# Will this change to a Trainium2 kernel pass its check?

The kernel runs 3 model parts in a row (fnetl, yuan, dsdec) on the 8 cores of one Trainium2 chip. It is written with Tile and Bass and kept as a source tree under src/, which a build step joins into one file. The check builds it, runs it in the instruction-level simulator with the race detector on, and compares the outputs with a reference. The source before the change passes.

## The change

~~~diff
--- a/src/common/constants.py
+++ b/src/common/constants.py
@@ -1,5 +1,5 @@
 import numpy as np
-from concourse import mybir
+from concourse import bass, mybir
 from src.common.stream import Load
 COPY = mybir.ActivationFunctionType.Copy
 IDENT, TURN_Y, TURN_D, CAUSAL, BLOCKS = 0, 128, 256, 384, 512
@@ -24,6 +24,11 @@
     for b in range(3):
         t[32 * b : 32 * b + 32, BLOCKS + b] = 1.0
     return t
+def own_mask(kit, row):
+    last = np.zeros((8 * 128, 1), np.float32)
+    last[7 * 128 :] = 1.0
+    table = kit.nc.inline_tensor(last, name="last_core")
+    return Load("MASK", kit.arena["MASK"], kit.arena["MASK"][:], table[bass.ds(row, 128), :])
 def vec(kit, name, first=0, count=None):
     at, blocks = VECTORS[name]
     return kit.arena["VECB"][:, at + first : at + first + (blocks if count is None else count)]
--- a/src/common/evacuate.py
+++ b/src/common/evacuate.py
@@ -1,5 +1,5 @@
 from src.common import fold
-def by_receiver(kit, s, blocks, banks, product, *, per_part, tokens):
+def by_receiver(kit, s, blocks, banks, product, *, per_part, tokens, after_part=None):
     nc, a, pe = kit.nc, kit.arena, kit.pe
     left = []
     for m in range(blocks):
@@ -17,4 +17,6 @@
         if m % per_part == per_part - 1:
             s.ends(kit.act, a[f"OUT{m // per_part}"])
             s.ends(kit.dve, a[f"OUT{m // per_part}"])
+            if after_part:
+                after_part(m // per_part)
 
--- a/src/common/exchange.py
+++ b/src/common/exchange.py
@@ -1,34 +1,41 @@
+from typing import NamedTuple
 from concourse import mybir
 from concourse.libnrt import PhysicalAddress, get_dma_mask_from_physical, logical_to_physical_core_id
 CORES = [list(range(8))]
 ARMS = 128
+class Part(NamedTuple):
+    src: object
+    dst: object
+    form: dict
+    slot: object = None
+def gather(src, dst):
+    return Part(src, dst, dict(repeat="R p f -> S p R f"))
+def scatter(src, dst):
+    return Part(src, dst, dict(rearrange="R p S f -> S p R f"))
+def to_root(src, dst, slot):
+    return Part(src, dst, {}, slot)
 class Exchange:
     def __init__(self, tc):
         self.tc = tc
-    def _send(self, parts, root=None, **form):
-        outs = [dst for _, dst in parts] + ([root[1]] if root else [])
+    def send(self, *parts):
+        outs = [part.dst for part in parts]
         with self.tc.collective(replica_groups=CORES, shared_outs=outs, sems=len(outs)) as cc:
-            steps = [
-                cc.remote_dma_broadcast_einops(dst, src, remote_sem=arrived, **form) for (src, dst), arrived in zip(parts, cc.sems)
-            ]
-            if root:
-                self._to_root(cc, cc.sems[len(parts)], *root)
-            for (_, dst), arrived, step in zip(parts, cc.sems, steps):
-                cc.wait_inc(arrived, step, acquire=[dst])
+            waits = []
+            for part, arrived in zip(parts, cc.sems):
+                if part.slot:
+                    self._to_root(cc, arrived, part)
+                else:
+                    waits.append((part, arrived, cc.remote_dma_broadcast_einops(part.dst, part.src, remote_sem=arrived, **part.form)))
+            for part, arrived, step in waits:
+                cc.wait_inc(arrived, step, acquire=[part.dst])
         self.tc.no_sync_barrier()
-    def gather(self, *parts, root=None, pattern="R p f -> S p R f"):
-        self._send(parts, root, repeat=pattern)
-    def scatter(self, *parts, root=None, pattern="R p S f -> S p R f"):
-        self._send(parts, root, rearrange=pattern)
-    def to_root(self, *root):
-        self._send((), root)
-    def _to_root(self, cc, arrived, src, dst, slot):
+    def _to_root(self, cc, arrived, part):
         for arm in self.tc.SwitchCoreId([mybir.EngineType.Pool], n=ARMS):
             rank, root = place_of(arm)
             engines = get_dma_mask_from_physical(int(arm), root.phys)
-            cc.remote_dma(slot(rank), src, remote_sem=arrived, pid=root.pnc, routing_id=root.rid, dma_engine_mask=engines)
+            cc.remote_dma(part.slot(rank), part.src, remote_sem=arrived, pid=root.pnc, routing_id=root.rid, dma_engine_mask=engines)
             if rank == 0:
-                cc.wait_inc(arrived, sum(masks_to_root(arm)), acquire=[dst])
+                cc.wait_inc(arrived, sum(masks_to_root(arm)), acquire=[part.dst])
     def on_root(self, engines):
         for arm in self.tc.SwitchCoreId(engines, n=ARMS):
             if place_of(arm)[0] == 0:
--- a/src/common/plan.py
+++ b/src/common/plan.py
@@ -7,20 +7,18 @@
     "C": 24576,
     "D": 16384,
     "F": 27648,
-    "H": 14336,
+    "H": 12288,
     "OUT": 10240,
     "IN": 10240,
     "W1": 2560,
-    "W2": 2560,
-    "W3": 1280,
-    "W4": 1280,
+    "W2": 6144,
     "W6": 4864,
     "W7": 1280,
     "W8": 1280,
     "W9": 1664,
     "W11": 4096,
     "W12": 768,
-    "W13": 3328,
+    "W13": 2304,
 }
 PLACES = {
     "CB": ("K", 0, (128, 640), bf),
@@ -38,6 +36,7 @@
     "LNR": ("K", 4320, (128, 160), f32),
     "GCR": ("K", 4960, (3, 512), bf),
     "QP": ("K", 5984, (128, 5, 3, 32), bf),
+    "MASK": ("K", 7488, (128, 1), f32),
     "ZERO": ("K", 6976, (128, 256), bf),
     "X": ("A", 0, (128, 5, 1024), bf),
     "CD": ("A", 10240, (128, 8, 1024), bf),
@@ -57,9 +56,9 @@
     "FOLD": ("H", 0, (128, 4, 256), bf),
     "VS": ("W1", 0, (128, 8, 80), f32),
     "CV": ("W2", 0, (128, 8, 80), f32),
-    "SQ": ("W3", 0, (128, 8, 80), bf),
-    "X1B0": ("W4", 0, (128, 4, 80), bf),
-    "X1B1": ("W4", 640, (128, 4, 80), bf),
+    "SQ": ("W2", 2560, (128, 8, 80), bf),
+    "X1B0": ("W2", 3840, (128, 4, 80), bf),
+    "X1B1": ("W2", 4480, (128, 4, 80), bf),
     "VB": ("W7", 0, (128, 8, 80), bf),
     "Y0T": ("W8", 0, (128, 8, 80), bf),
     "Y0G": ("F", 0, (80, 8, 1024), bf),
@@ -85,14 +84,15 @@
     "MIX": ("D", 14336, (128, 2, 320), bf),
     "X2": ("W1", 0, (128, 16, 40), f32),
     "HT": ("W2", 0, (128, 16, 40), f32),
-    "SQ2": ("W3", 0, (128, 16, 40), bf),
-    "H2T0": ("W4", 0, (128, 8, 40), bf),
-    "H2T1": ("W4", 640, (128, 8, 40), bf),
+    "SQ2": ("W2", 2560, (128, 16, 40), bf),
+    "H2T0": ("W2", 3840, (128, 8, 40), bf),
+    "H2T1": ("W2", 4480, (128, 8, 40), bf),
     "HID": ("W6", 0, (128, 6, 320), bf),
     "SG": ("W9", 0, (128, 2, 320), bf),
     "Y1T": ("W8", 0, (128, 16, 40), bf),
     "Y1R": ("W11", 0, (128, 2048), bf),
-    "Y1X": ("W12", 0, (128, 16, 24), bf),
+    "XM": ("W11", 0, (128, 16, 24), bf),
+    "P24": ("W7", 0, (128, 2, 8, 24), bf),
     "WG3": ("A", 0, (128, 16, 684), bf),
     "WU3": ("A", 21888, (128, 16, 684), bf),
     "LATT": ("B", 0, (128, 4, 3, 1024), bf),
@@ -103,22 +103,25 @@
     "ROT": ("F", 24576, (128, 3, 8, 64), bf),
     "WUK": ("H", 0, (128, 4, 256), bf),
     "WUV": ("H", 2048, (128, 4, 256), bf),
-    "WUKT": ("H", 4096, (128, 2, 512), bf),
-    "WO3": ("H", 6144, (128, 2, 2048), bf),
-    "GX": ("IN", 0, (128, 8, 384), bf),
+    "WUKT": ("B", 30720, (128, 2, 512), bf),
+    "WO3": ("H", 4096, (128, 2, 2048), bf),
+    "GX0": ("W2", 0, (128, 8, 192), bf),
+    "GX1": ("W2", 3072, (128, 8, 192), bf),
+    "X3T": ("W12", 0, (128, 16, 24), bf),
     "GO": ("OUT", 0, (128, 8, 384), bf),
     "X4": ("W1", 0, (128, 16, 24), f32),
     "HT3": ("W2", 0, (128, 16, 24), f32),
     "DR": ("W2", 0, (128, 576), f32),
-    "SQ3": ("W3", 0, (128, 16, 24), bf),
-    "H3T": ("W4", 0, (128, 16, 24), bf),
+    "SQ3": ("W2", 2560, (128, 16, 24), bf),
+    "H3T": ("W2", 3840, (128, 16, 24), bf),
     "PR": ("W6", 0, (128, 1040), bf),
     "PRT": ("W6", 2080, (128, 9, 96), bf),
     "CTX": ("W6", 3808, (128, 512), bf),
     "OS": ("W7", 0, (128, 16, 24), bf),
     "Y2T": ("W8", 0, (128, 16, 24), bf),
     "SG3": ("W9", 0, (128, 6, 24), f32),
-    "FS": ("W9", 576, (128, 16, 24), bf),
+    "FS0": ("W9", 576, (128, 8, 24), bf),
+    "FS1": ("W9", 960, (128, 8, 24), bf),
     "HID3": ("W9", 1344, (128, 6, 24), bf),
     "Y2R": ("W11", 0, (128, 2048), bf),
     "QS": ("W13", 0, (128, 8, 36), bf),
@@ -129,6 +132,6 @@
     "MX3": ("W13", 2112, (128, 2, 24), bf),
     "LNT": ("W13", 2208, (128, 5, 3), bf),
     "PD": ("W13", 2240, (128, 3), bf),
-    "LNB": ("W13", 2272, (128, 512), bf),
+    "LNB": ("D", 14592, (128, 512), bf),
 }
 
--- a/src/dsdec/config.py
+++ b/src/dsdec/config.py
@@ -7,7 +7,6 @@
 HID = 5472 // 8
 FT = [(128 * m, min(128, HID - 128 * m)) for m in range(6)]
 SCALE = 0.072168784
-LAST = 7
 ROW = 36
 ALL = ("core_a", "core_b", "hbm")
 SPEC = {
--- /dev/null
+++ b/src/dsdec/stage_enter.py
@@ -0,0 +1,21 @@
+from src.dsdec.config import KD
+def run(kit):
+    nc, a, pe, act, dve = kit.nc, kit.arena, kit.pe, kit.act, kit.dve
+    with kit.section("dsdec_enter") as s:
+        half = KD // 2
+        for part in range(2):
+            total = a.bank(part, 192)
+            for r in range(8):
+                ins = nc.tensor.matmul(total, a["CB"][:, :128], a[f"GX{part}"][:, r, :], start=r == 0, stop=r == 7)
+            line, engine = (act, nc.scalar) if part else (dve, nc.vector)
+            copy = nc.scalar.copy if part else nc.vector.tensor_copy
+            pe.hold(engine, pe.tick(ins))
+            s.ends(pe, a[f"GX{part}"])
+            x = a["X3T"][:, half * part : half * part + half, :]
+            line.tick(copy(x, total.rearrange("p (m t) -> p m t", m=half)))
+            s.ends(line, a["X3T"])
+        kit.stream.feed(20, after=(pe, pe.n))
+        s.last()
+        s.ends(pe, a["CB"])
+        s.ends_all(pe, act, dve)
+
--- a/src/dsdec/stage_ffn.py
+++ b/src/dsdec/stage_ffn.py
@@ -1,15 +1,14 @@
 from concourse import mybir
 from src.common.layout import cols, zero_tail
 from src.dsdec import small_norm
-from src.dsdec.config import B, FT, KD, LAST
+from src.dsdec.config import B, FT, KD
 ACTF, MULT = mybir.ActivationFunctionType, mybir.AluOpType.mult
 def run(kit):
     nc, a, pe, act, dve = kit.nc, kit.arena, kit.pe, kit.act, kit.dve
     with kit.section("dsdec_ffn") as s:
         ident, total = a["CB"][:, :128], a.bank(0, KD * B)
-        pe.tick(nc.tensor.matmul(total, ident, a["GX"][:, LAST, :], start=True, stop=False))
-        s.ends(pe, a["GX"])
-        kit.warm(s, 4, 4)
+        nc.tensor.matmul(total, ident, a["X3T"][:], start=True, stop=False)
+        kit.warm(s, 5, 4)
         dve.tick(zero_tail(nc.vector, a["HID3"]))
         for r in range(8):
             ins = nc.tensor.matmul(total, ident, a["GO"][:, r, :], start=False, stop=r == 7)
@@ -36,16 +35,21 @@
             gated = act.tick(nc.scalar.activation(a["SG3"][rows, m, :], gate[rows, m, :], ACTF.Silu))
             act.hold(nc.vector, gated)
             made = dve.tick(nc.vector.tensor_tensor(a["HID3"][rows, m, :], a["SG3"][rows, m, :], up[rows, m, :], MULT))
+        s.ends(pe, a["H3T"])
         dve.hold(nc.tensor, made)
-        out = a.bank(3, KD * B).rearrange("p (m t) -> p m t", m=KD)
-        for m in range(KD):
-            for k in range(len(FT)):
-                ins = nc.tensor.matmul(out[:, m, :], a["WDN"][:, k, cols(m)], a["HID3"][:, k, :], start=k == 0, stop=k == len(FT) - 1)
-        pe.hold(nc.scalar, pe.tick(ins))
-        act.tick(nc.scalar.copy(a["FS"][:], out))
-        s.ends(act, a["FS"])
+        for part in range(2):
+            out = a.bank(3 + part, KD // 2 * B).rearrange("p (m t) -> p m t", m=KD // 2)
+            for m in range(KD // 2):
+                for k in range(len(FT)):
+                    w = a["WDN"][:, k, cols(KD // 2 * part + m)]
+                    ins = nc.tensor.matmul(out[:, m, :], w, a["HID3"][:, k, :], start=k == 0, stop=k == len(FT) - 1)
+            line, engine = (act, nc.scalar) if part else (dve, nc.vector)
+            copy = nc.scalar.copy if part else nc.vector.tensor_copy
+            pe.hold(engine, pe.tick(ins))
+            line.tick(copy(a[f"FS{part}"][:], out))
+            s.ends(line, a[f"FS{part}"])
         s.last()
-        s.ends(pe, *a.get("GO", "CB", "SQ3", "ONES_B", "H3T", "WG3", "WU3", "HID3", "WDN"))
+        s.ends(pe, *a.get("X3T", "GO", "CB", "SQ3", "ONES_B", "WG3", "WU3", "HID3", "WDN"))
         s.ends(act, *a.get("SQ3", "LNR", "EPS", "SG3"))
         s.ends(dve, *a.get("X4", "HT3", "H3T", "LNR", "VECB", "SG3", "HID3"))
         s.ends_all(pe, act, dve)
--- a/src/dsdec/stage_finish.py
+++ b/src/dsdec/stage_finish.py
@@ -4,15 +4,16 @@
 def run(kit):
     nc, a, pe, act, dve = kit.nc, kit.arena, kit.pe, kit.act, kit.dve
     with kit.section("dsdec_finish") as s:
-        total = a.bank(0, KD * B)
         kit.warm(s, 4, 4)
-        for r in range(8):
-            ins = nc.tensor.matmul(total, a["CB"][:, :128], a["GX"][:, r, :], start=r == 0, stop=r == 7)
-        pe.hold(nc.vector, pe.tick(ins))
-        n = dve.tick(nc.vector.tensor_tensor(a["Y2T"][:], total.rearrange("p (m t) -> p m t", m=KD), a["X4"][:], ADD))
+        for part in range(2):
+            total, m = a.bank(part, 192), slice(KD // 2 * part, KD // 2 * part + KD // 2)
+            for r in range(8):
+                ins = nc.tensor.matmul(total, a["CB"][:, :128], a[f"GX{part}"][:, r, :], start=r == 0, stop=r == 7)
+            pe.hold(nc.vector, pe.tick(ins))
+            n = dve.tick(nc.vector.tensor_tensor(a["Y2T"][:, m, :], total.rearrange("p (m t) -> p m t", m=KD // 2), a["X4"][:, m, :], ADD))
         dve.hold(nc.tensor, n)
         for half in range(2):
-            rows = a.bank(1 + half, 1024, rows=B, dtype=BF)
+            rows = a.bank(2 + half, 1024, rows=B, dtype=BF)
             for j in range(8):
                 ins = nc.tensor.transpose(rows[:, 128 * j : 128 * j + 128], a["Y2T"][:, 8 * half + j, :], a["CB"][:, :128])
             line, engine = (dve, nc.vector) if half else (act, nc.scalar)
@@ -22,7 +23,7 @@
         s.ends(act, a["Y2R"])
         s.ends(dve, a["Y2R"])
         s.last()
-        s.ends(pe, *a.get("GX", "CB", "Y2T"))
+        s.ends(pe, *a.get("GX0", "GX1", "CB", "Y2T"))
         s.ends(dve, *a.get("X4", "Y2T"))
         s.ends_all(pe, act, dve)
 
--- a/src/dsdec/stage_queries.py
+++ b/src/dsdec/stage_queries.py
@@ -1,6 +1,6 @@
 from concourse import mybir
 from src.dsdec import small_norm
-from src.dsdec.config import B, DOWN, KC, KD, LAST, SCALE
+from src.dsdec.config import B, DOWN, KC, KD, SCALE
 ACTF = mybir.ActivationFunctionType
 def contract(kit, out, weights, first, count, moving):
     for k in range(KD):
@@ -11,14 +11,13 @@
 def run(kit):
     nc, a, pe, act, dve = kit.nc, kit.arena, kit.pe, kit.act, kit.dve
     with kit.section("dsdec_queries") as s:
-        x3, h = a["GX"][:, LAST, :].rearrange("p (m t) -> p m t", m=KD), a["H3T"]
+        x3, h = a["X3T"][:], a["H3T"]
         squared = act.tick(nc.scalar.activation(a["SQ3"][:], x3, ACTF.Square))
         dve.hold(nc.tensor, small_norm.run(kit, x3, "dsdec_g_a", a.bank(7, B), squared=squared))
         heads = a.bank(0, 4 * B).rearrange("p (j t) -> p j t", j=4)
         for j, (first, count) in enumerate(((0, 128), (192, 128), (128, 64), (320, 64))):
             ins = contract(kit, heads[:count, j, :], a["WQ3"], first, count, h)
         pe.hold(nc.scalar, pe.tick(ins))
-        kit.stream.feed(20, after=(pe, 1))
         nc.scalar.copy(a["QB"][:, 0:2, :], heads[:, 0:2, :])
         raw = act.tick(nc.scalar.copy(a["QB"][:64, 2:4, :], heads[:64, 2:4, :]))
         down = a.bank(1, B, rows=DOWN)
@@ -44,7 +43,7 @@
         s.ends(dve, a["QS"])
         s.last()
         s.ends(pe, *a.get("SQ3", "ONES_B", "H3T", "WQ3", "WKV", "WUKT", "QB", "M3"))
-        s.ends(act, *a.get("GX", "SQ3", "LNR", "EPS", "QB"))
-        s.ends(dve, *a.get("GX", "HT3", "H3T", "LNR", "VECB"))
+        s.ends(act, *a.get("X3T", "SQ3", "LNR", "EPS", "QB"))
+        s.ends(dve, *a.get("X3T", "HT3", "H3T", "LNR", "VECB"))
         s.ends_all(pe, act, dve)
 
--- a/src/fnetl/stage_rows.py
+++ b/src/fnetl/stage_rows.py
@@ -5,11 +5,12 @@
 from src.fnetl import dft
 from src.fnetl.config import ROWS
 MULT = mybir.AluOpType.mult
-def run(kit, row):
+def run(kit, rank):
     nc, a, pe, act, dve = kit.nc, kit.arena, kit.pe, kit.act, kit.dve
     with kit.section("fnetl_rows") as s:
-        own = kit.ins["fnetl_x"][bass.ds(row, ROWS), :]
-        constants.start_tables(kit, nc.scalar, [Load("XO", a["XO"], a["XO"][:ROWS, :], own)])
+        own = kit.ins["fnetl_x"][bass.ds(rank * ROWS, ROWS), :]
+        mask = constants.own_mask(kit, rank * 128)
+        constants.start_tables(kit, nc.scalar, [Load("XO", a["XO"], a["XO"][:ROWS, :], own), mask])
         kit.stream.feed(until="WK")
         nc.scalar.preload_act_table_set(norm.TABLES)
         identity = constants.cast_tables(kit)
--- a/src/schedule.py
+++ b/src/schedule.py
@@ -1,8 +1,9 @@
 from concourse import mybir
+from src.common.exchange import gather, scatter, to_root
 from src.common.kit import Kit
 from src.dsdec import config as dsdec_config
 from src.dsdec import loads as dsdec_loads
-from src.dsdec import stage_attend, stage_cache, stage_out, stage_queries
+from src.dsdec import stage_attend, stage_cache, stage_enter, stage_out, stage_queries
 from src.dsdec import stage_ffn as dsdec_ffn
 from src.dsdec import stage_finish as dsdec_finish
 from src.fnetl import config as fnetl_config
@@ -25,23 +26,21 @@
     dsdec(kit)
     assert not kit.stream.pending, kit.stream.pending[0].key
 def gather_halves(kit, name):
-    kit.exchange.gather(*((flat(kit.arena[f"{name}{part}"]), kit.arena[f"IN{part}"][:]) for part in range(2)))
+    kit.exchange.send(*(gather(flat(kit.arena[f"{name}{part}"]), kit.arena[f"IN{part}"][:]) for part in range(2)))
 def scatter_parts(kit):
-    kit.exchange.scatter(*((kit.arena[f"OUT{part}"][:], kit.arena[f"IN{part}"][:]) for part in range(2)))
+    kit.exchange.send(*(scatter(kit.arena[f"OUT{part}"][:], kit.arena[f"IN{part}"][:]) for part in range(2)))
 def store(kit, out, rows):
     for _ in kit.exchange.on_root([mybir.EngineType.SP]):
         kit.nc.sync.dma_start(out, rows, max_dma_last_dim=2048)
 def fnetl(kit):
-    row = kit.nc.scalar.partition_id() * fnetl_config.ROWS
-    stage_rows.run(kit, row)
+    stage_rows.run(kit, kit.nc.scalar.partition_id())
     gather_halves(kit, "X1B")
     stage_ffn.run(kit)
     scatter_parts(kit)
     stage_norm.run(kit)
 def yuan(kit):
-    a = kit.arena
-    rows = (a["Y0R"][:80, :], a["Y0G"][:], lambda r: a["Y0G"][:, r, :])
-    kit.exchange.gather((flat(a["ZN"]), a["GZ"][:]), root=rows)
+    a, send = kit.arena, kit.exchange.send
+    send(gather(flat(a["ZN"]), a["GZ"][:]), to_root(a["Y0R"][:80, :], a["Y0G"][:], lambda r: a["Y0G"][:, r, :]))
     prepare.turn_angles(kit, 0)
     stage_attention.run(kit)
     store(kit, kit.outs[0][:, :].rearrange("(r p) f -> p r f", r=8), a["Y0G"][:])
@@ -49,25 +48,26 @@
     yuan_norm.run(kit)
     gather_halves(kit, "H2T")
     yuan_ffn.run(kit)
-    scatter_parts(kit)
+    last_rows = [gather(a["P24"][:, part].rearrange("p m t -> p (m t)"), a[f"GX{part}"][:]) for part in range(2)]
+    rows = [scatter(a[f"OUT{part}"][:], a[f"IN{part}"][:]) for part in range(2)]
+    send(last_rows[0], rows[0], last_rows[1], rows[1])
+def dsdec(kit):
+    nc, a, send = kit.nc, kit.arena, kit.exchange.send
     stage_cache.prepare_weights(kit)
-    stage_finish.run(kit)
-def dsdec(kit):
-    nc, a, exchange = kit.nc, kit.arena, kit.exchange
-    exchange.gather((flat(a["Y1X"]), a["GX"][:]))
+    stage_enter.run(kit)
+    stage_queries.run(kit)
+    send(scatter(a["QS"][:], a["GQ"][:]))
     stage_cache.turn_sequence(kit, 1)
-    stage_queries.run(kit)
-    y1 = nc.dram_tensor("y1_rows", [320, 2048], mybir.dt.bfloat16)
-    rows = (a["Y1R"][:40, :], y1[:, :], lambda r: y1[40 * r : 40 * r + 40, :])
-    exchange.scatter((a["QS"][:], a["GQ"][:]), root=rows)
     stage_cache.turn_sequence(kit, 2)
     stage_attend.run(kit)
-    exchange.scatter((a["CS"][:], a["GC"][:]))
+    send(scatter(a["CS"][:], a["GC"][:]))
+    stage_finish.run(kit)
     stage_out.run(kit)
-    exchange.gather((flat(a["OS"]), a["GO"][:]))
+    y1 = nc.dram_tensor("y1_rows", [320, 2048], mybir.dt.bfloat16)
+    send(gather(flat(a["OS"]), a["GO"][:]), to_root(a["Y1R"][:40, :], y1[:, :], lambda r: y1[40 * r : 40 * r + 40, :]))
     dsdec_ffn.run(kit)
     store(kit, kit.outs[1][:, :], y1[:, :])
-    exchange.to_root(flat(a["FS"]), a["GX"][:], lambda r: a["GX"][:, r, :])
+    send(*(to_root(flat(a[f"FS{part}"]), a[f"GX{part}"][:], lambda r, part=part: a[f"GX{part}"][:, r, :]) for part in range(2)))
     dsdec_finish.run(kit)
     nc.sync.dma_start(kit.outs[2][:, :], a["Y2R"][:24, :])
 
--- a/src/yuan/config.py
+++ b/src/yuan/config.py
@@ -6,6 +6,7 @@
 HID = F // 8
 FT = [(128 * m, min(128, HID - 128 * m)) for m in range(6)]
 TT = [(0, 120), (120, 120), (240, 80)]
+LATE = 16
 SCALE = 0.088388348
 ALL = ("core_a", "core_b", "hbm")
 SPEC = {
--- a/src/yuan/stage_ffn.py
+++ b/src/yuan/stage_ffn.py
@@ -1,7 +1,7 @@
 from concourse import mybir
 from src.common import evacuate, norm
 from src.common.layout import cols, zero_tail
-from src.yuan.config import FT, KD, ROWS, T
+from src.yuan.config import FT, KD, LATE, ROWS, T
 SILU, MULT = mybir.ActivationFunctionType.Silu, mybir.AluOpType.mult
 BANKS = ((0, 1), (2, 3), (4, 5), (6, 7))
 def run(kit):
@@ -45,14 +45,20 @@
             for k in range(len(FT)):
                 if m == 0:
                     dve.hold(nc.tensor, made[k])
-                ins = nc.tensor.matmul(out, a["WDN"][:, k, cols(m)], a["HID"][:, k, :], start=k == 0, stop=k == len(FT) - 1)
-            return ins
+                nc.tensor.matmul(out, a["WDN"][:, k, cols(m)], a["HID"][:, k, :], start=k == 0, stop=False)
+            return nc.tensor.matmul(out[:, T - 24 :], a["CB"][:, :128], a["XM"][:, m, :], start=False, stop=True)
+        def last_rows(part):
+            act.hold(nc.vector)
+            dve.chain()
+            late = a[f"OUT{part}"][:, 7, :].rearrange("p (m t) -> p m t", m=8)[:, :, LATE:]
+            dve.tick(nc.vector.tensor_copy(a["P24"][:, part], late))
+            s.ends(dve, a["P24"])
         dve.hold(nc.tensor, made[2])
         kit.stream.hold(nc.tensor, "WDN")
-        evacuate.by_receiver(kit, s, KD, (4, 5, 6, 7, 0, 1, 2, 3), product, per_part=8, tokens=ROWS)
+        evacuate.by_receiver(kit, s, KD, (4, 5, 6, 7, 0, 1, 2, 3), product, per_part=8, tokens=ROWS, after_part=last_rows)
         s.last()
         s.ends(pool, a["HID"])
-        s.ends(pe, *a.get("HID", "WDN"))
+        s.ends(pe, *a.get("HID", "WDN", "XM", "CB"))
         s.ends(act, a["SG"])
         s.ends(dve, *a.get("SG", "HID"))
         s.ends_all(pe, act, dve)
--- a/src/yuan/stage_finish.py
+++ b/src/yuan/stage_finish.py
@@ -12,12 +12,7 @@
             line, engine = (act, nc.scalar) if part else (dve, nc.vector)
             copy = nc.scalar.copy if part else nc.vector.tensor_copy
             pe.hold(engine, full)
-            if part == 0:
-                kit.stream.feed(9, after=(pe, full))
             n = line.tick(copy(a["Y1T"][:, m, :], a.bank(part, 320).rearrange("p (m t) -> p m t", m=KZ)))
-            line.chain()
-            line.tick(copy(a["Y1X"][:, m, :], a["Y1T"][:, m, 16:40]))
-            s.ends(line, a["Y1X"])
             line.hold(nc.tensor, n)
             rows = a.bank(2 + part, 1024, rows=ROWS, dtype=mybir.dt.bfloat16)
             for j in range(KZ):
--- a/src/yuan/stage_norm.py
+++ b/src/yuan/stage_norm.py
@@ -1,7 +1,7 @@
 from concourse import mybir
 from src.common import fold, norm
 from src.common.constants import vec
-from src.yuan.config import D, KZ, ROWS
+from src.yuan.config import D, KZ, LATE, ROWS
 from src.yuan.enter import z_rows
 ACTF, ALU = mybir.ActivationFunctionType, mybir.AluOpType
 def run(kit):
@@ -33,9 +33,13 @@
             m, out = slice(KZ * part, KZ * part + KZ), a[f"H2T{part}"]
             dve.tick(nc.vector.tensor_tensor(out[:], a["HT"][:, m, :], norm.over(rate, KZ), ALU.mult))
             s.ends(dve, out)
+        late = a["X2"][:, :, LATE:]
+        dve.tick(nc.vector.tensor_scalar_mul(a["XM"][:], late, a["MASK"][:]))
+        dve.chain()
+        dve.tick(nc.vector.tensor_tensor(late, late, a["XM"][:], ALU.subtract))
         s.last()
         s.ends(pe, *a.get("Y0T", "SQ2", "ONES_B", "CB"))
         s.ends(act, *a.get("SQ2", "LNR", "EPS"))
-        s.ends(dve, *a.get("X2", "HT", "LNR", "VECB"))
+        s.ends(dve, *a.get("XM", "MASK", "X2", "HT", "LNR", "VECB"))
         s.ends_all(pe, act, dve)
 
~~~

## Review

No result has been printed yet; the diff moves tiles in src/common/plan.py, adds a stage and reorders exchanges. How does src/common/plan.py place the slots and tiles before the change, above all CB, K, W1 to W13, B, D and H?

~~~text
$ cat -n src/common/plan.py | sed -n '1,80p'
1	from concourse import mybir
2	bf, f32 = mybir.dt.bfloat16, mybir.dt.float32
3	REGIONS = {
4	    "K": 7552,
5	    "A": 44032,
6	    "B": 32768,
7	    "C": 24576,
8	    "D": 16384,
9	    "F": 27648,
10	    "H": 14336,
11	    "OUT": 10240,
12	    "IN": 10240,
13	    "W1": 2560,
14	    "W2": 2560,
15	    "W3": 1280,
16	    "W4": 1280,
17	    "W6": 4864,
18	    "W7": 1280,
19	    "W8": 1280,
20	    "W9": 1664,
21	    "W11": 4096,
22	    "W12": 768,
23	    "W13": 3328,
24	}
25	PLACES = {
26	    "CB": ("K", 0, (128, 640), bf),
27	    "ONES_B": ("K", 1280, (128, 128), bf),
28	    "IDF": ("K", 1536, (128, 128), f32),
29	    "VECB": ("K", 2048, (128, 108), bf),
30	    "YGA": ("K", 2272, (128, 16), f32),
31	    "EPS": ("K", 2336, (128, 1), f32),
32	    "TURN3": ("K", 2368, (128, 2), bf),
33	    "COS2": ("K", 2400, (128, 320), bf),
34	    "SIN2": ("K", 3040, (128, 320), bf),
35	    "M3": ("K", 3680, (128, 128), bf),
36	    "M3S": ("K", 3936, (128, 64), bf),
37	    "STAT": ("K", 4064, (128, 64), f32),
38	    "LNR": ("K", 4320, (128, 160), f32),
39	    "GCR": ("K", 4960, (3, 512), bf),
40	    "QP": ("K", 5984, (128, 5, 3, 32), bf),
41	    "ZERO": ("K", 6976, (128, 256), bf),
42	    "X": ("A", 0, (128, 5, 1024), bf),
43	    "CD": ("A", 10240, (128, 8, 1024), bf),
44	    "SD": ("A", 26624, (128, 8, 1024), bf),
45	    "CT": ("C", 0, (128, 2, 640), bf),
46	    "X1R": ("C", 0, (128, 8, 80), f32),
47	    "CTT": ("C", 2560, (128, 5, 160), bf),
48	    "PT": ("C", 4160, (128, 8, 2, 80), bf),
49	    "XO": ("C", 6720, (128, 1024), bf),
50	    "TABF": ("C", 8768, (128, 512), f32),
51	    "VECR": ("C", 10816, (128, 128), bf),
52	    "CSN": ("C", 11584, (128, 2, 3, 128), bf),
53	    "Y0R": ("C", 13120, (128, 1024), bf),
54	    "H1": ("C", 15360, (128, 4, 640), bf),
55	    "WU1": ("D", 0, (128, 8, 512), bf),
56	    "WD1": ("D", 8192, (128, 4, 1024), bf),
57	    "FOLD": ("H", 0, (128, 4, 256), bf),
58	    "VS": ("W1", 0, (128, 8, 80), f32),
59	    "CV": ("W2", 0, (128, 8, 80), f32),
60	    "SQ": ("W3", 0, (128, 8, 80), bf),
61	    "X1B0": ("W4", 0, (128, 4, 80), bf),
62	    "X1B1": ("W4", 640, (128, 4, 80), bf),
63	    "VB": ("W7", 0, (128, 8, 80), bf),
64	    "Y0T": ("W8", 0, (128, 8, 80), bf),
65	    "Y0G": ("F", 0, (80, 8, 1024), bf),
66	    "OUT0": ("OUT", 0, (128, 8, 320), bf),
67	    "OUT1": ("OUT", 5120, (128, 8, 320), bf),
68	    "IN0": ("IN", 0, (128, 8, 320), bf),
69	    "IN1": ("IN", 5120, (128, 8, 320), bf),
70	    "WG": ("A", 0, (128, 16, 688), bf),
71	    "WU": ("A", 22016, (128, 16, 688), bf),
72	    "WQ": ("B", 0, (128, 16, 256), bf),
73	    "WK": ("B", 8192, (128, 16, 256), bf),
74	    "WV": ("B", 16384, (128, 16, 256), bf),
75	    "WO": ("B", 24576, (128, 2, 2048), bf),
76	    "WDN": ("C", 0, (128, 6, 2048), bf),
77	    "ZN": ("W12", 0, (128, 8, 40), bf),
78	    "GZ": ("IN", 0, (128, 8, 320), bf),
79	    "GZC": ("IN", 5120, (128, 8, 320), bf),
80	    "PTT": ("D", 0, (128, 2, 3, 320), bf),
~~~

The rest of src/common/plan.py is needed as well. Which tiles lie in slots A, B, D, F, H and W1 to W13 in lines 81 to 133 before the change?

~~~text
$ cat -n src/common/plan.py | sed -n '81,133p'
81	    "V": ("D", 3840, (128, 3, 256), bf),
82	    "P": ("D", 5376, (128, 2, 3, 320), bf),
83	    "QK": ("D", 9216, (128, 4, 320), bf),
84	    "AB": ("D", 11776, (128, 2, 2, 320), bf),
85	    "MIX": ("D", 14336, (128, 2, 320), bf),
86	    "X2": ("W1", 0, (128, 16, 40), f32),
87	    "HT": ("W2", 0, (128, 16, 40), f32),
88	    "SQ2": ("W3", 0, (128, 16, 40), bf),
89	    "H2T0": ("W4", 0, (128, 8, 40), bf),
90	    "H2T1": ("W4", 640, (128, 8, 40), bf),
91	    "HID": ("W6", 0, (128, 6, 320), bf),
92	    "SG": ("W9", 0, (128, 2, 320), bf),
93	    "Y1T": ("W8", 0, (128, 16, 40), bf),
94	    "Y1R": ("W11", 0, (128, 2048), bf),
95	    "Y1X": ("W12", 0, (128, 16, 24), bf),
96	    "WG3": ("A", 0, (128, 16, 684), bf),
97	    "WU3": ("A", 21888, (128, 16, 684), bf),
98	    "LATT": ("B", 0, (128, 4, 3, 1024), bf),
99	    "ROTT": ("B", 24576, (128, 3, 1024), bf),
100	    "WQ3": ("D", 0, (128, 16, 384), bf),
101	    "WKV": ("D", 12288, (128, 16, 72), bf),
102	    "LAT": ("F", 0, (128, 3, 8, 512), bf),
103	    "ROT": ("F", 24576, (128, 3, 8, 64), bf),
104	    "WUK": ("H", 0, (128, 4, 256), bf),
105	    "WUV": ("H", 2048, (128, 4, 256), bf),
106	    "WUKT": ("H", 4096, (128, 2, 512), bf),
107	    "WO3": ("H", 6144, (128, 2, 2048), bf),
108	    "GX": ("IN", 0, (128, 8, 384), bf),
109	    "GO": ("OUT", 0, (128, 8, 384), bf),
110	    "X4": ("W1", 0, (128, 16, 24), f32),
111	    "HT3": ("W2", 0, (128, 16, 24), f32),
112	    "DR": ("W2", 0, (128, 576), f32),
113	    "SQ3": ("W3", 0, (128, 16, 24), bf),
114	    "H3T": ("W4", 0, (128, 16, 24), bf),
115	    "PR": ("W6", 0, (128, 1040), bf),
116	    "PRT": ("W6", 2080, (128, 9, 96), bf),
117	    "CTX": ("W6", 3808, (128, 512), bf),
118	    "OS": ("W7", 0, (128, 16, 24), bf),
119	    "Y2T": ("W8", 0, (128, 16, 24), bf),
120	    "SG3": ("W9", 0, (128, 6, 24), f32),
121	    "FS": ("W9", 576, (128, 16, 24), bf),
122	    "HID3": ("W9", 1344, (128, 6, 24), bf),
123	    "Y2R": ("W11", 0, (128, 2048), bf),
124	    "QS": ("W13", 0, (128, 8, 36), bf),
125	    "GQ": ("W13", 576, (128, 8, 36), bf),
126	    "CS": ("W13", 1152, (128, 8, 24), bf),
127	    "GC": ("W13", 1536, (128, 8, 24), bf),
128	    "QB": ("W13", 1920, (128, 4, 24), bf),
129	    "MX3": ("W13", 2112, (128, 2, 24), bf),
130	    "LNT": ("W13", 2208, (128, 5, 3), bf),
131	    "PD": ("W13", 2240, (128, 3), bf),
132	    "LNB": ("W13", 2272, (128, 512), bf),
133	}
~~~

Hazards to test: slot W2 shared by GX0 and GX1; stale GX0 and GX1 on cores other than the root; feeds. How does stream.feed in src/common/stream.py count its loads, and what does its after argument wait for?

~~~text
$ cat -n src/common/stream.py | sed -n '1,50p'
1	from collections import namedtuple
2	RING = 12
3	Load = namedtuple("Load", "key target dst src")
4	Ticket = namedtuple("Ticket", "section sem value")
5	def kilobytes(load):
6	    return load.dst.free_nbytes() / 1024
7	class Stream:
8	    def __init__(self, tc):
9	        self.nc = tc.nc
10	        self.sems = [tc.alloc_semaphore(f"stream_{i}") for i in range(RING)]
11	        self.counts = [0] * RING
12	        self.turn = 0
13	        self.section = None
14	        self.pending, self.tickets = [], {}
15	        self.side, self.side_count = tc.alloc_semaphore("stream_side"), 0
16	    def enter(self, section):
17	        self.section, self.counts, self.side_count = section, [0] * RING, 0
18	    def plan(self, *lists):
19	        for loads in lists:
20	            self.pending += loads
21	    def feed(self, size=None, *, until=None, after=None):
22	        if after:
23	            after[0].hold(self.nc.sync, after[1])
24	        if until:
25	            size = sum(map(kilobytes, self.pending[: 1 + max(i for i, x in enumerate(self.pending) if x.key == until)]))
26	        while self.pending and size >= kilobytes(self.pending[0]) - 0.01:
27	            load = self.pending.pop(0)
28	            size -= kilobytes(load)
29	            self.start(load)
30	    def aside(self, engine, loads):
31	        for load in loads:
32	            engine.dma_start(load.dst, load.src).then_inc(self.side, 16)
33	        self.side_count += 16 * len(loads)
34	        for load in loads:
35	            self.section.at(self.side, self.side_count, (load.target,))
36	            self.tickets[load.key] = [Ticket(self.section, self.side, self.side_count)]
37	    def start(self, load):
38	        engine = self.nc.sync
39	        i = self.turn % RING
40	        self.turn += 1
41	        if self.counts[i]:
42	            engine.wait_ge(self.sems[i], self.counts[i])
43	        engine.dma_start(load.dst, load.src).then_inc(self.sems[i], 16)
44	        self.counts[i] += 16
45	        self.section.at(self.sems[i], self.counts[i], (load.target,))
46	        self.tickets.setdefault(load.key, []).append(Ticket(self.section, self.sems[i], self.counts[i]))
47	    def hold(self, engine, *keys):
48	        for ticket in (t for key in keys for t in self.tickets[key]):
49	            if ticket.section is self.section:
50	                engine.wait_ge(ticket.sem, ticket.value)
~~~

stream.py shows feed takes whole loads within a size, that loads start on nc.sync and that after holds nc.sync. For the order of the feeds in the new stage, src/dsdec/loads.py decides: which tiles does it load and in which order?

~~~text
$ cat -n src/dsdec/loads.py | sed -n '1,30p'
1	from src.common import layout
2	from src.common.stream import Load
3	from src.dsdec.config import HID, KC, MINE, TILES
4	def cache(kit):
5	    a, ins, out = kit.arena, kit.ins, []
6	    for b in range(MINE):
7	        whole = ins["dsdec_lat_past"][b].rearrange("(p t) c -> p t c", t=TILES)
8	        out += [Load("LAT", a["LAT"], a["LAT"][:, b, t : t + 4], whole[:, t : t + 4]) for t in (0, 4)]
9	    rot = ins["dsdec_rot_past"][:, :, :].rearrange("b (p t) c -> p b t c", t=TILES)
10	    return out + [Load("ROT", a["ROT"], a["ROT"][:], rot)]
11	def angles(kit):
12	    t, out = kit.arena["TURN3"], []
13	    for c, name in enumerate(("dsdec_cos", "dsdec_sin")):
14	        out += [Load("TURN3", t, t[32 * h : 32 * h + 32, c : c + 1], kit.ins[name][:, :].rearrange("o e -> e o")) for h in range(2)]
15	    return out
16	def latent(kit, place, name):
17	    return Load(place, kit.arena[place], kit.arena[place][:], kit.ins[name][:, :, :].rearrange("(k p) h e -> p k (h e)", k=KC))
18	def plan(kit):
19	    a, ins, out = kit.arena, kit.ins, angles(kit) + cache(kit)
20	    out += [latent(kit, "WUK", "dsdec_w_uk"), latent(kit, "WUV", "dsdec_w_uv")]
21	    out += layout.load(kit, "WQ3", "dsdec_w_q") + layout.load(kit, "WKV", "dsdec_w_kv")
22	    out.append(Load("GCR", a["GCR"], a["GCR"][:, :], ins["dsdec_g_c"][:].unsqueeze(0).to_broadcast([3, 512])))
23	    src = ins["dsdec_w_o"]
24	    out += [Load("WO3", a["WO3"], a["WO3"][:, h, :], src[128 * h : 128 * h + 128, :]) for h in range(2)]
25	    gate, up = layout.load(kit, "WG3", "dsdec_w_gate", 2), layout.load(kit, "WU3", "dsdec_w_up", 2)
26	    for pair in zip(gate, up):
27	        out += pair
28	    wd, src = a["WDN"], ins["dsdec_w_down"]
29	    out += [Load("WD3", wd, wd[:, k, :], src[128 * k : 128 * k + 128, :]) for k in range(5)]
30	    return out + [Load("WD3", wd, wd[: HID - 640, 5, :], src[640:HID, :])]
~~~

plan.py placed HT3, SQ3 and H3T in W2, W3 and W4 before the change. Which engines write and read HT3 in src/dsdec/small_norm.py, and in which order?

~~~text
$ cat -n src/dsdec/small_norm.py | sed -n '1,14p'
1	from concourse import mybir
2	from src.common import norm
3	from src.common.constants import vec
4	from src.dsdec.config import B, D, KD
5	ACTF, ALU = mybir.ActivationFunctionType, mybir.AluOpType
6	def run(kit, src, gain, total, *, squared):
7	    nc, a, pe, act, dve = kit.nc, kit.arena, kit.pe, kit.act, kit.dve
8	    dve.tick(nc.vector.tensor_tensor(a["HT3"][:], src, norm.along(vec(kit, gain), B), ALU.mult))
9	    act.hold(nc.tensor, squared)
10	    pe.hold(nc.scalar, pe.tick(norm.column_sum(kit, total, a["SQ3"][:])))
11	    count, rate = norm.inverse_rms(kit, total, B, D)
12	    act.hold(nc.vector, count)
13	    dve.chain()
14	    return dve.tick(nc.vector.tensor_tensor(a["H3T"][:], a["HT3"][:], norm.over(rate, KD), ALU.mult))
~~~

Which lines of lib/concourse name an uninitialised read or what a nonfinite operand raises?

~~~text
$ grep -rnE '(TILE_ARENA|tile arena|_arena\b.*(alias|owner|bytes)|[Nn]on-?finite|NaNs? |uninitiali[sz]ed|owner of|not finite)' lib/concourse
(library or docs, not printed)
~~~

plan.py and small_norm.py show HT3 is written in f32 by the vector engine. For the end values of H3T, the tiles left in W2 and what other cores read, src/dsdec/stage_ffn.py decides: in which order do PE, act and dve touch GX, X4, H3T and HID3?

~~~text
$ cat -n src/dsdec/stage_ffn.py | sed -n '6,51p'
6	def run(kit):
7	    nc, a, pe, act, dve = kit.nc, kit.arena, kit.pe, kit.act, kit.dve
8	    with kit.section("dsdec_ffn") as s:
9	        ident, total = a["CB"][:, :128], a.bank(0, KD * B)
10	        pe.tick(nc.tensor.matmul(total, ident, a["GX"][:, LAST, :], start=True, stop=False))
11	        s.ends(pe, a["GX"])
12	        kit.warm(s, 4, 4)
13	        dve.tick(zero_tail(nc.vector, a["HID3"]))
14	        for r in range(8):
15	            ins = nc.tensor.matmul(total, ident, a["GO"][:, r, :], start=False, stop=r == 7)
16	        x4 = total.rearrange("p (m t) -> p m t", m=KD)
17	        pe.hold(nc.scalar, pe.tick(ins))
18	        squared = act.tick(nc.scalar.activation(a["SQ3"][:], x4, ACTF.Square))
19	        act.hold(nc.vector, squared)
20	        dve.tick(nc.vector.tensor_copy(a["X4"][:], x4))
21	        dve.chain()
22	        dve.hold(nc.tensor, small_norm.run(kit, a["X4"][:], "dsdec_g_m", a.bank(7, B), squared=squared))
23	        nc.scalar.preload_act_table(ACTF.Silu)
24	        pe.hold(nc.sync)
25	        gate, up = (a.bank(bank, len(FT) * B).rearrange("p (m t) -> p m t", m=len(FT)) for bank in (1, 2))
26	        for out, name in ((gate, "WG3"), (up, "WU3")):
27	            for m, (first, count) in enumerate(FT):
28	                for k in range(KD):
29	                    ins = nc.tensor.matmul(out[:count, m, :], a[name][:, k, first : first + count], a["H3T"][:, k, :], start=k == 0, stop=k == KD - 1)
30	            if name == "WG3":
31	                pe.hold(nc.scalar, pe.tick(ins))
32	        pe.hold(nc.vector, pe.tick(ins))
33	        dve.chain()
34	        parts = ((slice(0, 128), slice(0, 5)), (slice(0, FT[5][1]), slice(5, 6)))
35	        for rows, m in parts:
36	            gated = act.tick(nc.scalar.activation(a["SG3"][rows, m, :], gate[rows, m, :], ACTF.Silu))
37	            act.hold(nc.vector, gated)
38	            made = dve.tick(nc.vector.tensor_tensor(a["HID3"][rows, m, :], a["SG3"][rows, m, :], up[rows, m, :], MULT))
39	        dve.hold(nc.tensor, made)
40	        out = a.bank(3, KD * B).rearrange("p (m t) -> p m t", m=KD)
41	        for m in range(KD):
42	            for k in range(len(FT)):
43	                ins = nc.tensor.matmul(out[:, m, :], a["WDN"][:, k, cols(m)], a["HID3"][:, k, :], start=k == 0, stop=k == len(FT) - 1)
44	        pe.hold(nc.scalar, pe.tick(ins))
45	        act.tick(nc.scalar.copy(a["FS"][:], out))
46	        s.ends(act, a["FS"])
47	        s.last()
48	        s.ends(pe, *a.get("GO", "CB", "SQ3", "ONES_B", "H3T", "WG3", "WU3", "HID3", "WDN"))
49	        s.ends(act, *a.get("SQ3", "LNR", "EPS", "SG3"))
50	        s.ends(dve, *a.get("X4", "HT3", "H3T", "LNR", "VECB", "SG3", "HID3"))
51	        s.ends_all(pe, act, dve)
~~~

The diff moves feed(9) out of src/yuan/stage_finish.py and puts feed(20) in the new stage; loads.py in dsdec shows the order WQ3, WKV, GCR, WO3, WG3 and WU3. How does the old src/schedule.py order planning, sections and exchanges?

~~~text
$ cat -n src/schedule.py | sed -n '12,72p'
12	from src.yuan import loads as yuan_loads
13	from src.yuan import prepare, stage_attention, stage_finish
14	from src.yuan import stage_ffn as yuan_ffn
15	from src.yuan import stage_norm as yuan_norm
16	def spec():
17	    return {**fnetl_config.SPEC, **yuan_config.SPEC, **dsdec_config.SPEC}
18	def flat(t):
19	    return t[:].rearrange("p m t -> p (m t)")
20	def run(tc, ins, outs):
21	    kit = Kit(tc, ins, outs)
22	    kit.stream.plan(fnetl_loads.plan(kit), yuan_loads.plan(kit), dsdec_loads.plan(kit))
23	    fnetl(kit)
24	    yuan(kit)
25	    dsdec(kit)
26	    assert not kit.stream.pending, kit.stream.pending[0].key
27	def gather_halves(kit, name):
28	    kit.exchange.gather(*((flat(kit.arena[f"{name}{part}"]), kit.arena[f"IN{part}"][:]) for part in range(2)))
29	def scatter_parts(kit):
30	    kit.exchange.scatter(*((kit.arena[f"OUT{part}"][:], kit.arena[f"IN{part}"][:]) for part in range(2)))
31	def store(kit, out, rows):
32	    for _ in kit.exchange.on_root([mybir.EngineType.SP]):
33	        kit.nc.sync.dma_start(out, rows, max_dma_last_dim=2048)
34	def fnetl(kit):
35	    row = kit.nc.scalar.partition_id() * fnetl_config.ROWS
36	    stage_rows.run(kit, row)
37	    gather_halves(kit, "X1B")
38	    stage_ffn.run(kit)
39	    scatter_parts(kit)
40	    stage_norm.run(kit)
41	def yuan(kit):
42	    a = kit.arena
43	    rows = (a["Y0R"][:80, :], a["Y0G"][:], lambda r: a["Y0G"][:, r, :])
44	    kit.exchange.gather((flat(a["ZN"]), a["GZ"][:]), root=rows)
45	    prepare.turn_angles(kit, 0)
46	    stage_attention.run(kit)
47	    store(kit, kit.outs[0][:, :].rearrange("(r p) f -> p r f", r=8), a["Y0G"][:])
48	    scatter_parts(kit)
49	    yuan_norm.run(kit)
50	    gather_halves(kit, "H2T")
51	    yuan_ffn.run(kit)
52	    scatter_parts(kit)
53	    stage_cache.prepare_weights(kit)
54	    stage_finish.run(kit)
55	def dsdec(kit):
56	    nc, a, exchange = kit.nc, kit.arena, kit.exchange
57	    exchange.gather((flat(a["Y1X"]), a["GX"][:]))
58	    stage_cache.turn_sequence(kit, 1)
59	    stage_queries.run(kit)
60	    y1 = nc.dram_tensor("y1_rows", [320, 2048], mybir.dt.bfloat16)
61	    rows = (a["Y1R"][:40, :], y1[:, :], lambda r: y1[40 * r : 40 * r + 40, :])
62	    exchange.scatter((a["QS"][:], a["GQ"][:]), root=rows)
63	    stage_cache.turn_sequence(kit, 2)
64	    stage_attend.run(kit)
65	    exchange.scatter((a["CS"][:], a["GC"][:]))
66	    stage_out.run(kit)
67	    exchange.gather((flat(a["OS"]), a["GO"][:]))
68	    dsdec_ffn.run(kit)
69	    store(kit, kit.outs[1][:, :], y1[:, :])
70	    exchange.to_root(flat(a["FS"]), a["GX"][:], lambda r: a["GX"][:, r, :])
71	    dsdec_finish.run(kit)
72	    nc.sync.dma_start(kit.outs[2][:, :], a["Y2R"][:24, :])
~~~

schedule.py line 71 calls dsdec_finish outside any core arm, and stage_ffn.py line 22 shows HT3 is written on each core before to_root. lib/concourse/timeline_sim.py line 176 and lib/concourse/test_utils.py line 19 name an uninitialised read check and NonfiniteError. What does the check on reads compare, tensor names or bytes?

~~~text
$ grep -rnE '(check_uninitialized_reads|UninitializedRead|UninitError|NonfiniteError|BASS_SIM_TILE_ARENA|sbuf_owner|last_writer)' lib/concourse
(library or docs, not printed)
~~~

Removing feed(9) could starve later holds: which lines of src feed the stream or hold on its loads?

~~~text
$ grep -rnE 'stream\.(feed|hold|aside)|partition_id|on_root|is_root|SwitchCoreId' src
src/schedule.py:32:    for _ in kit.exchange.on_root([mybir.EngineType.SP]):
src/schedule.py:35:    row = kit.nc.scalar.partition_id() * fnetl_config.ROWS
src/common/constants.py:37:    kit.stream.aside(engine, loads + extra)
src/common/constants.py:39:    nc, dve, a, hold = kit.nc, kit.dve, kit.arena, kit.stream.hold
src/common/constants.py:48:    kit.stream.hold(nc.vector, "TABF")
src/common/constants.py:50:    kit.stream.hold(nc.tensor, "VECR")
src/common/exchange.py:26:        for arm in self.tc.SwitchCoreId([mybir.EngineType.Pool], n=ARMS):
src/common/exchange.py:32:    def on_root(self, engines):
src/common/exchange.py:33:        for arm in self.tc.SwitchCoreId(engines, n=ARMS):
src/fnetl/stage_rows.py:13:        kit.stream.feed(until="WK")
src/fnetl/stage_ffn.py:83:        kit.stream.feed(until="WV", after=(pe, 2))
src/fnetl/stage_ffn.py:84:        kit.stream.feed(24)
src/fnetl/dft.py:7:    nc, a, pe, act, dve, hold = kit.nc, kit.arena, kit.pe, kit.act, kit.dve, kit.stream.hold
src/dsdec/stage_cache.py:35:        kit.stream.aside(nc.scalar, [Load("M3S", a["M3S"], a["M3S"][8:72, :], m3)])
src/dsdec/stage_attend.py:86:        kit.stream.feed(until="WD3", after=(pe, counts[0]))
src/dsdec/stage_queries.py:21:        kit.stream.feed(20, after=(pe, 1))
src/yuan/stage_ffn.py:26:                kit.stream.feed(until="WO3", after=(pe, pe.tick(ins)))
src/yuan/stage_ffn.py:42:        kit.stream.feed(32, after=(pe, full))
src/yuan/stage_ffn.py:51:        kit.stream.hold(nc.tensor, "WDN")
src/yuan/stage_attention.py:10:        kit.stream.feed(40, after=(pe, 2))
src/yuan/stage_finish.py:16:                kit.stream.feed(9, after=(pe, full))
src/yuan/prepare.py:15:                kit.stream.hold(nc.scalar, place)
~~~

The feed at stage_attend.py line 86 runs until WD3, so no load is starved. The grep in lib/ pointed to lib/concourse/bass_interp_rust.pyi line 453 on check_uninitialized_reads and lines 169 and 1202 on NonfiniteError. Must a read find each byte last written through the tensor that it names, and is that the default?

~~~text
$ cat -n lib/concourse/bass_interp_rust.pyi | sed -n '438,475p'
(library or docs, not printed)
~~~

The stub answers yes: lines 461 to 463 say that by default a read of unwritten bytes, or of bytes another tensor wrote last, raises. GX0 and GX1 in W2 meet this in dsdec_finish on cores that receive nothing. Does the check report a bad read there? Remote readiness in the collective and register arithmetic in fnetl were not read and stay open.

## Verdict

1. The change moves the gather buffer from GX in IN to GX0 (W2, 0 to 3072) and GX1 (W2, 3072 to 6144). HT3 occupies W2 0 to 1536, SQ3 2560 to 3328, H3T 3840 to 4608.
2. Remote readiness was not read inside the collective and stays open.
3. The feed in stage_attend.py line 86 runs until WD3, so dropping feed(9) starves nothing.
4. WUKT at B 30720 follows ROTT, which ends there; LNB at D 14592 follows WKV, which ends there. MASK at K 7488 follows ZERO, which ends there.
5. The last to_root writes GX0 and GX1 on the root alone, yet schedule.py line 71 runs dsdec_finish on each core, where PE reads both.
6. Before, other cores read GX as their own earlier gather had written it in IN. Now small_norm.py lines 8 and 14 and stage_ffn.py line 18 have written HT3, H3T and SQ3 over bytes of GX0 and GX1 in W2.
7. bass_interp_rust.pyi lines 461 to 463 make such a read raise by default. HT3 in f32 read as bf16 would likely give NaN too, but the read fails first. This weighs most: bad read.

Forecast: bad read.

## The check

~~~text
tile_stack_fnetl_yuan_dsdec.py: 41 modules, 1745 lines
E   concourse.bass_interp.WorkerFailure: Worker process crashed during simulation: 2 (exit code 1), 4 (exit code 1), 5 (exit code 1), 6 (exit code 1), 7 (exit code 1), 8 (exit code 1)
E   Worker 2 raised RuntimeError: Attempt to read data for sbuf tensor timed_kernel/GX0_2322 (id: 83) accessed memory that's potentially conflicting with
E     - timed_kernel/HT3_2472 (debug: Some(OpDebugInfo(OpDebugInfoData { op_name: None, tensorizer_id: None, filename: Some("tile_stack_fnetl_yuan_dsdec.py"), lineno: Some(215), bass_funcname: Some("common_arena__Arena.__getitem__"), kernel_name: Some("test_tile_stack_fnetl_yuan_dsdec:timed_kernel"), 
E    [len(self.mem_ids) = 118]
E   caused by RuntimeError: in instruction I-3952: OpDebugInfo(OpDebugInfoData { op_name: None, tensorizer_id: None, filename: Some("tile_stack_fnetl_yuan_dsdec.py"), lineno: Some(900), bass_funcname: Some("dsdec_stage_finish__run"), kernel_name: Some("test_tile_stack_fnetl_yuan_dsdec:timed_kernel"), 
E   (The other workers' errors are in this exception's `raised`, and on stderr.)
1 failed
~~~

## Finding the cause

The message answers yes: worker 2 reads GX0 in dsdec_stage_finish on bytes last written through HT3. Which lines of the changed src/dsdec/stage_ffn.py leave the vector engine idle ahead of GO, where a receive buffer in IN could be filled with zeros?

~~~text
$ cat -n src/dsdec/stage_ffn.py | sed -n '1,55p'
1	from concourse import mybir
2	from src.common.layout import cols, zero_tail
3	from src.dsdec import small_norm
4	from src.dsdec.config import B, FT, KD
5	ACTF, MULT = mybir.ActivationFunctionType, mybir.AluOpType.mult
6	def run(kit):
7	    nc, a, pe, act, dve = kit.nc, kit.arena, kit.pe, kit.act, kit.dve
8	    with kit.section("dsdec_ffn") as s:
9	        ident, total = a["CB"][:, :128], a.bank(0, KD * B)
10	        nc.tensor.matmul(total, ident, a["X3T"][:], start=True, stop=False)
11	        kit.warm(s, 5, 4)
12	        dve.tick(zero_tail(nc.vector, a["HID3"]))
13	        for r in range(8):
14	            ins = nc.tensor.matmul(total, ident, a["GO"][:, r, :], start=False, stop=r == 7)
15	        x4 = total.rearrange("p (m t) -> p m t", m=KD)
16	        pe.hold(nc.scalar, pe.tick(ins))
17	        squared = act.tick(nc.scalar.activation(a["SQ3"][:], x4, ACTF.Square))
18	        act.hold(nc.vector, squared)
19	        dve.tick(nc.vector.tensor_copy(a["X4"][:], x4))
20	        dve.chain()
21	        dve.hold(nc.tensor, small_norm.run(kit, a["X4"][:], "dsdec_g_m", a.bank(7, B), squared=squared))
22	        nc.scalar.preload_act_table(ACTF.Silu)
23	        pe.hold(nc.sync)
24	        gate, up = (a.bank(bank, len(FT) * B).rearrange("p (m t) -> p m t", m=len(FT)) for bank in (1, 2))
25	        for out, name in ((gate, "WG3"), (up, "WU3")):
26	            for m, (first, count) in enumerate(FT):
27	                for k in range(KD):
28	                    ins = nc.tensor.matmul(out[:count, m, :], a[name][:, k, first : first + count], a["H3T"][:, k, :], start=k == 0, stop=k == KD - 1)
29	            if name == "WG3":
30	                pe.hold(nc.scalar, pe.tick(ins))
31	        pe.hold(nc.vector, pe.tick(ins))
32	        dve.chain()
33	        parts = ((slice(0, 128), slice(0, 5)), (slice(0, FT[5][1]), slice(5, 6)))
34	        for rows, m in parts:
35	            gated = act.tick(nc.scalar.activation(a["SG3"][rows, m, :], gate[rows, m, :], ACTF.Silu))
36	            act.hold(nc.vector, gated)
37	            made = dve.tick(nc.vector.tensor_tensor(a["HID3"][rows, m, :], a["SG3"][rows, m, :], up[rows, m, :], MULT))
38	        s.ends(pe, a["H3T"])
39	        dve.hold(nc.tensor, made)
40	        for part in range(2):
41	            out = a.bank(3 + part, KD // 2 * B).rearrange("p (m t) -> p m t", m=KD // 2)
42	            for m in range(KD // 2):
43	                for k in range(len(FT)):
44	                    w = a["WDN"][:, k, cols(KD // 2 * part + m)]
45	                    ins = nc.tensor.matmul(out[:, m, :], w, a["HID3"][:, k, :], start=k == 0, stop=k == len(FT) - 1)
46	            line, engine = (act, nc.scalar) if part else (dve, nc.vector)
47	            copy = nc.scalar.copy if part else nc.vector.tensor_copy
48	            pe.hold(engine, pe.tick(ins))
49	            line.tick(copy(a[f"FS{part}"][:], out))
50	            s.ends(line, a[f"FS{part}"])
51	        s.last()
52	        s.ends(pe, *a.get("X3T", "GO", "CB", "SQ3", "ONES_B", "WG3", "WU3", "HID3", "WDN"))
53	        s.ends(act, *a.get("SQ3", "LNR", "EPS", "SG3"))
54	        s.ends(dve, *a.get("X4", "HT3", "H3T", "LNR", "VECB", "SG3", "HID3"))
55	        s.ends_all(pe, act, dve)
~~~

Which lines of the changed src/dsdec/stage_finish.py read and release GX0 and GX1 on each core?

~~~text
$ cat -n src/dsdec/stage_finish.py | sed -n '1,29p'
1	from concourse import mybir
2	from src.dsdec.config import B, KD
3	ADD, BF = mybir.AluOpType.add, mybir.dt.bfloat16
4	def run(kit):
5	    nc, a, pe, act, dve = kit.nc, kit.arena, kit.pe, kit.act, kit.dve
6	    with kit.section("dsdec_finish") as s:
7	        kit.warm(s, 4, 4)
8	        for part in range(2):
9	            total, m = a.bank(part, 192), slice(KD // 2 * part, KD // 2 * part + KD // 2)
10	            for r in range(8):
11	                ins = nc.tensor.matmul(total, a["CB"][:, :128], a[f"GX{part}"][:, r, :], start=r == 0, stop=r == 7)
12	            pe.hold(nc.vector, pe.tick(ins))
13	            n = dve.tick(nc.vector.tensor_tensor(a["Y2T"][:, m, :], total.rearrange("p (m t) -> p m t", m=KD // 2), a["X4"][:, m, :], ADD))
14	        dve.hold(nc.tensor, n)
15	        for half in range(2):
16	            rows = a.bank(2 + half, 1024, rows=B, dtype=BF)
17	            for j in range(8):
18	                ins = nc.tensor.transpose(rows[:, 128 * j : 128 * j + 128], a["Y2T"][:, 8 * half + j, :], a["CB"][:, :128])
19	            line, engine = (dve, nc.vector) if half else (act, nc.scalar)
20	            copy = nc.vector.tensor_copy if half else nc.scalar.copy
21	            pe.hold(engine, pe.tick(ins))
22	            line.tick(copy(a["Y2R"][:B, 1024 * half : 1024 * half + 1024], rows))
23	        s.ends(act, a["Y2R"])
24	        s.ends(dve, a["Y2R"])
25	        s.last()
26	        s.ends(pe, *a.get("GX0", "GX1", "CB", "Y2T"))
27	        s.ends(dve, *a.get("X4", "Y2T"))
28	        s.ends_all(pe, act, dve)
~~~

In the changed src/schedule.py, which line fills GX0 and GX1 last, and where does yuan's stage_finish, the last reader of IN0 and IN1, stand against it?

~~~text
$ cat -n src/schedule.py | sed -n '40,73p'
40	    stage_norm.run(kit)
41	def yuan(kit):
42	    a, send = kit.arena, kit.exchange.send
43	    send(gather(flat(a["ZN"]), a["GZ"][:]), to_root(a["Y0R"][:80, :], a["Y0G"][:], lambda r: a["Y0G"][:, r, :]))
44	    prepare.turn_angles(kit, 0)
45	    stage_attention.run(kit)
46	    store(kit, kit.outs[0][:, :].rearrange("(r p) f -> p r f", r=8), a["Y0G"][:])
47	    scatter_parts(kit)
48	    yuan_norm.run(kit)
49	    gather_halves(kit, "H2T")
50	    yuan_ffn.run(kit)
51	    last_rows = [gather(a["P24"][:, part].rearrange("p m t -> p (m t)"), a[f"GX{part}"][:]) for part in range(2)]
52	    rows = [scatter(a[f"OUT{part}"][:], a[f"IN{part}"][:]) for part in range(2)]
53	    send(last_rows[0], rows[0], last_rows[1], rows[1])
54	def dsdec(kit):
55	    nc, a, send = kit.nc, kit.arena, kit.exchange.send
56	    stage_cache.prepare_weights(kit)
57	    stage_enter.run(kit)
58	    stage_queries.run(kit)
59	    send(scatter(a["QS"][:], a["GQ"][:]))
60	    stage_cache.turn_sequence(kit, 1)
61	    stage_cache.turn_sequence(kit, 2)
62	    stage_attend.run(kit)
63	    send(scatter(a["CS"][:], a["GC"][:]))
64	    stage_finish.run(kit)
65	    stage_out.run(kit)
66	    y1 = nc.dram_tensor("y1_rows", [320, 2048], mybir.dt.bfloat16)
67	    send(gather(flat(a["OS"]), a["GO"][:]), to_root(a["Y1R"][:40, :], y1[:, :], lambda r: y1[40 * r : 40 * r + 40, :]))
68	    dsdec_ffn.run(kit)
69	    store(kit, kit.outs[1][:, :], y1[:, :])
70	    send(*(to_root(flat(a[f"FS{part}"]), a[f"GX{part}"][:], lambda r, part=part: a[f"GX{part}"][:, r, :]) for part in range(2)))
71	    dsdec_finish.run(kit)
72	    nc.sync.dma_start(kit.outs[2][:, :], a["Y2R"][:24, :])
~~~

The message did not show who uses region IN after the change. Which lines of src name IN, GZ, GX or a tile in region IN?

~~~text
$ grep -rnE '"IN"|IN\{|"IN[01]"|"GZC?"|GX|"FX' src
src/schedule.py:29:    kit.exchange.send(*(gather(flat(kit.arena[f"{name}{part}"]), kit.arena[f"IN{part}"][:]) for part in range(2)))
src/schedule.py:31:    kit.exchange.send(*(scatter(kit.arena[f"OUT{part}"][:], kit.arena[f"IN{part}"][:]) for part in range(2)))
src/schedule.py:43:    send(gather(flat(a["ZN"]), a["GZ"][:]), to_root(a["Y0R"][:80, :], a["Y0G"][:], lambda r: a["Y0G"][:, r, :]))
src/schedule.py:51:    last_rows = [gather(a["P24"][:, part].rearrange("p m t -> p (m t)"), a[f"GX{part}"][:]) for part in range(2)]
src/schedule.py:52:    rows = [scatter(a[f"OUT{part}"][:], a[f"IN{part}"][:]) for part in range(2)]
src/schedule.py:70:    send(*(to_root(flat(a[f"FS{part}"]), a[f"GX{part}"][:], lambda r, part=part: a[f"GX{part}"][:, r, :]) for part in range(2)))
src/common/plan.py:12:    "IN": 10240,
src/common/plan.py:67:    "IN0": ("IN", 0, (128, 8, 320), bf),
src/common/plan.py:68:    "IN1": ("IN", 5120, (128, 8, 320), bf),
src/common/plan.py:77:    "GZ": ("IN", 0, (128, 8, 320), bf),
src/common/plan.py:78:    "GZC": ("IN", 5120, (128, 8, 320), bf),
src/common/plan.py:108:    "GX0": ("W2", 0, (128, 8, 192), bf),
src/common/plan.py:109:    "GX1": ("W2", 3072, (128, 8, 192), bf),
src/common/fold.py:8:    nc, a, got = kit.nc, kit.arena, kit.arena[f"IN{part}"]
src/fnetl/stage_ffn.py:31:        got = a[f"IN{part}"][:].rearrange("p r (k t) -> p r k t", k=4)
src/fnetl/stage_ffn.py:88:        s.ends(pe, *a.get("IN0", "IN1", "WU1"))
src/dsdec/stage_enter.py:9:                ins = nc.tensor.matmul(total, a["CB"][:, :128], a[f"GX{part}"][:, r, :], start=r == 0, stop=r == 7)
src/dsdec/stage_enter.py:13:            s.ends(pe, a[f"GX{part}"])
src/dsdec/stage_finish.py:11:                ins = nc.tensor.matmul(total, a["CB"][:, :128], a[f"GX{part}"][:, r, :], start=r == 0, stop=r == 7)
src/dsdec/stage_finish.py:26:        s.ends(pe, *a.get("GX0", "GX1", "CB", "Y2T"))
src/yuan/project.py:10:        self.z = a["GZ"][:].rearrange("p r (k t) -> p r k t", k=KZ)
src/yuan/project.py:12:        by_block = a["GZC"][:].rearrange("p k (r t) -> p k r t", r=8)
src/yuan/project.py:46:            z = kit.arena["GZC"][:, k, first : first + count]
src/yuan/stage_ffn.py:10:        parts = [a[f"IN{part}"][:].rearrange("p r (k t) -> p r k t", k=KD // 2) for part in range(2)]
src/yuan/stage_ffn.py:41:        s.ends(pe, *a.get("IN0", "IN1", "WG", "WU"))
src/yuan/stage_attention.py:18:        s.ends(kit.pool, *a.get("GZ", "GZC"))
src/yuan/attend.py:84:    s.ends(pe, *a.get("GZ", "WK", "WQ"))
src/yuan/attend.py:99:    s.ends(pe, *a.get("GZC", "WV"))
~~~

The message did not show whether shared_outs holds remote writes back until local work on the tile is over. Which lines of lib/concourse/tile.py describe shared_outs and its release?

~~~text
$ grep -rnE shared_outs lib/concourse/tile.py
(library or docs, not printed)
~~~

The grep in lib/concourse/tile.py pointed to lines 2329 to 2445 for the collective's shared_outs. The source grep shows IN last read through IN0 and IN1 by fold, ahead of stage_out. Does the collective hold remote writes back until each core's local writes on a shared output are over?

~~~text
$ cat -n lib/concourse/tile.py | sed -n '2338,2410p'
(library or docs, not printed)
~~~

The docstring in lib/concourse/tile.py, lines 2343 to 2355, has the barrier awaited ahead of the collective context's first operation in any basic block, with the first barrier step carrying the shared tensors (on HBM pairs the second); it does not spell out local writes. Does a separate zero-filled pair of receive tiles in IN cure the read on the cores other than the root?

Worker 2 reads GX0 in dsdec_stage_finish (src/dsdec/stage_finish.py line 11) and finds bytes last written through HT3. GX0 lies at W2 0 to 3072 and HT3 at W2 0 to 1536. The gathers listed at src/schedule.py line 51 and sent at line 53 write GX0 and GX1 on each core; afterwards small_norm.py line 8 writes HT3, and SQ3 (W2 2560 to 3328) and H3T (W2 3840 to 4608) overwrite further bytes. The to_root sends at line 70 refill both tiles on the root core, but dsdec_finish runs on each core. The change set this off in src/common/plan.py by moving GX from IN, where on the cores other than the root it kept its own earlier gather until the end, onto W2. The listed crashes are workers 2, 4, 5, 6, 7 and 8.

~~~diff
--- a/src/common/plan.py
+++ b/src/common/plan.py
@@ -107,6 +107,8 @@
     "WO3": ("H", 4096, (128, 2, 2048), bf),
     "GX0": ("W2", 0, (128, 8, 192), bf),
     "GX1": ("W2", 3072, (128, 8, 192), bf),
+    "FX0": ("IN", 0, (128, 8, 192), bf),
+    "FX1": ("IN", 3072, (128, 8, 192), bf),
     "X3T": ("W12", 0, (128, 16, 24), bf),
     "GO": ("OUT", 0, (128, 8, 384), bf),
     "X4": ("W1", 0, (128, 16, 24), f32),
--- a/src/dsdec/stage_ffn.py
+++ b/src/dsdec/stage_ffn.py
@@ -10,6 +10,9 @@
         nc.tensor.matmul(total, ident, a["X3T"][:], start=True, stop=False)
         kit.warm(s, 5, 4)
         dve.tick(zero_tail(nc.vector, a["HID3"]))
+        for part in range(2):
+            dve.tick(nc.vector.memset(a[f"FX{part}"][:], 0.0))
+            s.ends(dve, a[f"FX{part}"])
         for r in range(8):
             ins = nc.tensor.matmul(total, ident, a["GO"][:, r, :], start=False, stop=r == 7)
         x4 = total.rearrange("p (m t) -> p m t", m=KD)
--- a/src/dsdec/stage_finish.py
+++ b/src/dsdec/stage_finish.py
@@ -8,7 +8,7 @@
         for part in range(2):
             total, m = a.bank(part, 192), slice(KD // 2 * part, KD // 2 * part + KD // 2)
             for r in range(8):
-                ins = nc.tensor.matmul(total, a["CB"][:, :128], a[f"GX{part}"][:, r, :], start=r == 0, stop=r == 7)
+                ins = nc.tensor.matmul(total, a["CB"][:, :128], a[f"FX{part}"][:, r, :], start=r == 0, stop=r == 7)
             pe.hold(nc.vector, pe.tick(ins))
             n = dve.tick(nc.vector.tensor_tensor(a["Y2T"][:, m, :], total.rearrange("p (m t) -> p m t", m=KD // 2), a["X4"][:, m, :], ADD))
         dve.hold(nc.tensor, n)
@@ -23,7 +23,7 @@
         s.ends(act, a["Y2R"])
         s.ends(dve, a["Y2R"])
         s.last()
-        s.ends(pe, *a.get("GX0", "GX1", "CB", "Y2T"))
+        s.ends(pe, *a.get("FX0", "FX1", "CB", "Y2T"))
         s.ends(dve, *a.get("X4", "Y2T"))
         s.ends_all(pe, act, dve)
 
--- a/src/schedule.py
+++ b/src/schedule.py
@@ -67,7 +67,7 @@
     send(gather(flat(a["OS"]), a["GO"][:]), to_root(a["Y1R"][:40, :], y1[:, :], lambda r: y1[40 * r : 40 * r + 40, :]))
     dsdec_ffn.run(kit)
     store(kit, kit.outs[1][:, :], y1[:, :])
-    send(*(to_root(flat(a[f"FS{part}"]), a[f"GX{part}"][:], lambda r, part=part: a[f"GX{part}"][:, r, :]) for part in range(2)))
+    send(*(to_root(flat(a[f"FS{part}"]), a[f"FX{part}"][:], lambda r, part=part: a[f"FX{part}"][:, r, :]) for part in range(2)))
     dsdec_finish.run(kit)
     nc.sync.dma_start(kit.outs[2][:, :], a["Y2R"][:24, :])
 
~~~

The check likely passes: the cores other than the root read zeros last written through FX0 and FX1, the root reads the eight arrived blocks, and IN has no other tenant after yuan's stage_finish. A remaining risk is a race on the root between the fill and the remote writes, which shared_outs should order.

~~~text
tile_stack_fnetl_yuan_dsdec.py: 41 modules, 1750 lines
Relative error of output 0 in the simulator: 2.731e-03
Relative error of output 1 in the simulator: 6.265e-03
Relative error of output 2 in the simulator: 7.225e-03
1 passed
~~~

The fix was run again with one part left out at a time (lines of the changed kernel):
- src/common/plan.py:110: needed; without it: E   KeyError: 'FX0'
- src/dsdec/stage_ffn.py:13: needed; without it: E   concourse.bass_interp.WorkerFailure: Worker process crashed during simulation: 2 (exit code 1)
- src/dsdec/stage_finish.py:11: needed; without it: E   AssertionError: done= leaves out ['GX0', 'GX1']: the section would drain
- src/dsdec/stage_finish.py:26: needed; without it: E   AssertionError: done= leaves out ['FX0', 'FX1']: the section would drain
- src/schedule.py:70: needed; without it: E   AssertionError: relative error 3.922724e-01 > 2e-2 in output 2

## Why

In src/common/plan.py the change moved the gather buffer from GX in IN to GX0 and GX1 in W2, where HT3, SQ3 and H3T also lie. The gathers sent in src/schedule.py fill GX0 and GX1 on each core; later small_norm.py writes HT3 over bytes of GX0. The closing to_root sends refill both tiles on the root alone, yet dsdec_finish reads them on each core. The first run bears this out: worker 2 raised on reading GX0 in dsdec_stage_finish, naming HT3. With FX0 and FX1 in IN, zero-filled in src/dsdec/stage_ffn.py, the check passed; without the fill worker 2 crashed, and what it raised is not printed.

In these runs a tile refilled on the root alone but read on each core held where its bytes on the other cores were last written through it, and failed once HT3 had overwritten part of them.

Read before the verdict: src/common/plan.py:1-80, src/common/plan.py:81-133, src/common/stream.py:1-50, src/dsdec/loads.py:1-30, src/dsdec/small_norm.py:1-14, src/dsdec/stage_ffn.py:6-51, src/schedule.py:12-72, lib/concourse/bass_interp_rust.pyi:438-475.
